# Will this change to a Trainium2 kernel pass its check?

The kernel runs 3 model parts in a row (fnetb, mingru, cerebras) on the 8 cores of one Trainium2 chip. It is written with Tile and Bass and kept as a source tree under src/, which a build step joins into one file. The check builds it, runs it in the instruction-level simulator with the race detector on, and compares the outputs with a reference. The source before the change passes.

## The change

~~~diff
--- a/src/cerebras/intake.py
+++ b/src/cerebras/intake.py
@@ -31,14 +31,14 @@
         c.holds(tick, mem["h_t"], c.bank[h], mem["cols"])
     c.holds(c.pe, *c.names("rows_in", "ident"), c.bank[0], c.bank[1])
     return {j: ready[j] for i in range(3) for j in (i, 6 + i, 3 + i, 9 + i)}
-def flip_others(core, counts):
+def flip_others(core, counts, ready):
     c, mem, out, bank = core, core.mem, core.mem["h_half"], core.bank[0][:, 0:384].rearrange("p (i t) -> p i t", i=6)
     wait(c.PE, c.dve, counts[0])
     wait(c.PE, c.act, counts[1])
     for i in range(6):
         ins = c.PE.matmul(bank[:, i, :], lhsT=mem["rows_in"][64:128, 128 * i : 128 * i + 128], rhs=mem["ident"][64:128, 64:128], start=True, stop=True)
     v = c.pe.by(ins)
-    wait(c.DVE, *c.act.now)
+    waits(c.DVE, ready.values())
     c.DVE.tensor_copy(out[:, :, 0:64], mem["h_t"][:, bass.ds(c.places.first[6], 6), :])
     wait(c.DVE, c.pe, v)
     columns = lambda name: mem["cols"][:, bass.ds(c.places.first[6] + c.columns.first[name], 6)].unsqueeze(2).broadcast_to([128, 6, 64])
--- a/src/cerebras/out.py
+++ b/src/cerebras/out.py
@@ -7,7 +7,7 @@
     wait(c.PE, c.pool, c.sliced)
     c.PE.matmul(out, lhsT=mem["ident"][:], rhs=mem["x_slice"][:], start=True, stop=False)
     c.PE.matmul(out, lhsT=mem["ones"][:], rhs=mem["o_bias"][:], start=False, stop=False)
-    warm(c, 12)
+    warm(c, 40)
     wait(c.PE, *c.links.mix.now)
     for head in range(12):
         g, i = divmod(head, 3)
--- a/src/common/shared.py
+++ b/src/common/shared.py
@@ -4,7 +4,7 @@
     "send": ("act", 12288, (128, 768), BF), "rows": ("act", 13824, (128, 768), BF), "keep": ("act", 15360, (128, 768), BF),
     **{f"recv{e}": ("act", 16896 + 1536 * e, (128, 768), BF) for e in range(4)},
     "stat": ("act", 39424, (128, 8), F32), "raw": ("act", 39456, (128, 12), F32), "spare": ("act", 39520, (128, 8), F32),
-    "recv4": ("act", 33120, (128, 768), BF), "own": ("act", 38528, (128, 2, 128), BF),
+    "recv4": ("act", 34656, (128, 768), BF), "own": ("act", 38528, (128, 2, 128), BF),
     "square_sums": ("act", 39552, (128, 2), F32), "diag": ("act", 13824, (128, 128), BF),
 }
 
--- a/src/plan.py
+++ b/src/plan.py
@@ -29,7 +29,7 @@
     deep, shallow = (lambda: core.stream.keep(DEEP)), (lambda: core.stream.keep(DEPTH))
     rows += [*gates[1:3], shallow, *gates[3:], *keys(2, 4), *y, *o, *keys(4, 7), deep, *gated[:2], *early(0, 2), *keys(7, 10), *gated[2:], shallow]
     rows += [*keys(10, 14), *gated_down, deep, *early(2, 8), shallow, *keys(14, 16), *later(8, 12), ("block sent",), *heads[:2], ("rows sent",)]
-    rows += [*heads[2:], *later(12, 16), *dense[:7]]
-    rows += [("mixed",), lambda: core.stream.cut_at(SHORT), *dense[7:9], ("summed",), lambda: core.stream.cut_at(RUN), *dense[9:]]
+    rows += [*heads[2:], *later(12, 16), *dense[:6]]
+    rows += [("mixed",), lambda: core.stream.cut_at(SHORT), *dense[6:8], ("summed",), lambda: core.stream.cut_at(RUN), *dense[8:]]
     core.stream.list(rows)
 
--- a/src/schedule.py
+++ b/src/schedule.py
@@ -131,7 +131,7 @@
     sums.send(c, 3, blocks.product(c, 0, counts), s=0)
     c.marks["block sent"] = c.sum_sent
     c.stream.pump()
-    c.keys.flip("adadadada")
+    c.keys.flip("adadadadadadad")
     return counts
 def hand_over(c, counts):
     summed = sums.receive(c, 3)
@@ -143,14 +143,13 @@
     wait(c.POOL, c.dve, d)
     row_in, stat_in = c.mem["row_in"], c.mem["stat_in"][:, 0:4]
     own, other = (lambda t: lambda r: t[64 * (r % 2) : 64 * (r % 2) + 64]), (lambda t: lambda r: t[64 - 64 * (r % 2) : 128 - 64 * (r % 2)])
-    c.links.fan_out(c.links.rows, (row_in[0:64], own(rows[:])))
-    c.marks["rows sent"] = c.pool, c.links.fan_out(c.links.others, (row_in[64:128], other(rows[:])))
+    c.marks["rows sent"] = c.pool, c.links.fan_out(c.links.rows, (row_in[0:64], own(rows[:])))
     c.stream.pump()
     counted = norm.stats(c, [rows[:, 0:384], rows[:, 384:768]], cerebras.EPS, True, [(c.act, a), (c.dve, d)], quick=True)
     wait(c.POOL, *counted[1])
     stat = c.mem["stat"][:, 0:4]
     c.links.fan_out(c.links.stats, (stat_in[0:64], own(stat)))
-    v = c.links.fan_out(c.links.others, (stat_in[64:128], other(stat)), await_=(c.links.rows, c.links.stats))
+    v = c.links.fan_out(c.links.others, (row_in[64:128], other(rows[:])), (stat_in[64:128], other(stat)), await_=(c.links.rows, c.links.stats))
     c.holds(c.pool, *c.names("rows", "row_in", "stat", "stat_in"))
     c.holds(c.dve, rows)
     return v
@@ -163,16 +162,16 @@
 def attention(c, arrived):
     mem = c.mem
     c.stream.pump()
-    c.keys.flip("adadadada")
+    c.keys.flip("adad")
     assert c.keys.n == BANKS
     c.stream.pump()
     normalized = intake.normalize(c, [(c.pool, arrived)], slice(0, 64))
-    warm(c, 24)
+    warm(c, 8)
     ready = intake.flip(c, normalized)
     normalized = intake.normalize(c, [c.links.others.now], slice(64, 128))
     warm(c, 6)
     q = heads.query(c, ready)
-    half = intake.flip_others(c, normalized)
+    half = intake.flip_others(c, normalized, ready)
     preload(c, F.Exp)
     scores.cached(c, c.keys, q, 0, 48)
     k = heads.key(c, half)
@@ -191,18 +190,19 @@
     preload(c, F.Sqrt)
     mix.exchange(c, mixed)
     c.stream.pump()
+def dense_part(c):
+    output.exchange(c, output.project(c))
+    c.stream.pump()
+    c.holds(c.pool, *c.parts[0])
     a, d = sums.send(c, 4, blocks.product(c, 1, c.gated))
     c.second_read = [(c.act, a), (c.dve, d)]
-def dense_part(c):
-    output.exchange(c, output.project(c))
+    c.stream.pump()
+    warm(c, 40)
+    ready = widen.flip(c, widen.normalize(c))
+    preload(c, F.Gelu_apprx_tanh)
     blocks.second(c)
-    c.stream.pump()
-    c.holds(c.pool, *c.parts[0])
     wait(c.POOL, *c.dve.now)
     send_rows(c, 1, lambda r: c.mem["keep" if r % 2 else "rows"][:])
-    warm(c, 90)
-    ready = widen.flip(c, widen.normalize(c))
-    preload(c, F.Gelu_apprx_tanh)
     warm(c, 12)
     dense.exchange(c, dense.shares(c, ready))
     c.holds(c.pool, *c.parts[1])
~~~

## Review

The diff moves the tile recv4 from offset 33120 to 34656 in src/common/shared.py. That hunk shows part of one table, so the first question is which other entries of the table lie at 34656 to 36192.

~~~text
$ cat -n src/common/shared.py | sed -n '1,60p'
1	from src.common.arena import BF, F32
2	PLAN = {
3	    "xt0": ("act", 0, (128, 2, 6, 128), BF), "xt1": ("act", 3072, (128, 2, 6, 128), BF), "hidden": ("act", 6144, (128, 12, 256), BF),
4	    "send": ("act", 12288, (128, 768), BF), "rows": ("act", 13824, (128, 768), BF), "keep": ("act", 15360, (128, 768), BF),
5	    **{f"recv{e}": ("act", 16896 + 1536 * e, (128, 768), BF) for e in range(4)},
6	    "stat": ("act", 39424, (128, 8), F32), "raw": ("act", 39456, (128, 12), F32), "spare": ("act", 39520, (128, 8), F32),
7	    "recv4": ("act", 33120, (128, 768), BF), "own": ("act", 38528, (128, 2, 128), BF),
8	    "square_sums": ("act", 39552, (128, 2), F32), "diag": ("act", 13824, (128, 128), BF),
9	}
~~~

Lines 3 to 8 of src/common/shared.py show no other entry between 34656 and 36192 in this table, but "act" is an area that other tables may fill. The hunk's "act" name leads to this grep: which tables place tiles in "act", and at which offsets?

~~~text
$ grep -rnE '"act", ?[0-9]|"act", [a-z]|PLAN|recv4|"recv|recv\{' src
src/common/sums.py:22:    c, out, into = core, core.mem["send"], core.mem[f"recv{e}"]
src/common/sums.py:32:    c, counts, came = core, [], core.mem[f"recv{e}"]
src/common/shared.py:2:PLAN = {
src/common/shared.py:3:    "xt0": ("act", 0, (128, 2, 6, 128), BF), "xt1": ("act", 3072, (128, 2, 6, 128), BF), "hidden": ("act", 6144, (128, 12, 256), BF),
src/common/shared.py:4:    "send": ("act", 12288, (128, 768), BF), "rows": ("act", 13824, (128, 768), BF), "keep": ("act", 15360, (128, 768), BF),
src/common/shared.py:5:    **{f"recv{e}": ("act", 16896 + 1536 * e, (128, 768), BF) for e in range(4)},
src/common/shared.py:6:    "stat": ("act", 39424, (128, 8), F32), "raw": ("act", 39456, (128, 12), F32), "spare": ("act", 39520, (128, 8), F32),
src/common/shared.py:7:    "recv4": ("act", 33120, (128, 768), BF), "own": ("act", 38528, (128, 2, 128), BF),
src/common/shared.py:8:    "square_sums": ("act", 39552, (128, 2), F32), "diag": ("act", 13824, (128, 128), BF),
src/common/consts.py:5:PLAN = {
src/common/columns.py:6:PLAN = {"cols": ("const", 1024, (128, 112), F32), "vecs0": ("const", 1472, (24, 128), BF), "vecs1": ("const", 1728, (84, 128), BF)}
src/fnetb/plan.py:7:    "wide": ("values", LATER + 9216, (128, 768), F32), "gain_row": ("act", 23040, (1, 768), BF), "bias_row": ("act", 24576, (1, 768), BF),
src/plan.py:11:    for table in (consts.PLAN, columns.PLAN, shared.PLAN, fnetb.TENSORS, mingru.TENSORS, cerebras.TENSORS):
src/mingru/plan.py:10:    "step_t": ("act", 35680, (12, 128), F32), "steps_t": ("act", 31584, (96, 2, 128), F32), "picked": ("act", 32608, (96, 128), F32), "opened": ("act", 3072, (128, 2, 256), BF),
src/mingru/blocks.py:27:    c.dve.by(c.DVE.tensor_tensor(mem["keep"][:], mem["send"][:], mem["recv4"][:], op=ADD))
src/mingru/blocks.py:28:    c.holds(c.dve, *c.names("keep", "send", "recv4"))
src/cerebras/plan.py:6:    "row_in": ("act", 16896, (128, 768), BF), "rows_in": ("act", 23040, (128, 768), BF), "stat_in": ("act", 39584, (128, 8), F32),
src/cerebras/plan.py:7:    "h_half": ("act", 10240, (128, 6, 128), BF), "gained": ("act", 1536, (128, 384), F32), "k_out": ("act", 11776, (128, 192), BF),
src/cerebras/plan.py:8:    "k_in": ("act", 18432, (128, 192), BF), "v_out": ("act", 23040, (128, 384), BF), "v_in": ("act", 21696, (64, 384), BF),
src/cerebras/plan.py:9:    "all_mix": ("act", 26112, (128, 8, 192), BF),
src/cerebras/plan.py:10:    "all_x": ("act", 18432, (128, 8, 102), F32), "x_sent": ("act", 29600, (128, 102), F32), "h_t": ("act", 3072, (128, 12, 64), BF), "q_t": ("act", 4608, (128, 192), BF),
src/cerebras/plan.py:11:    "k_t": ("act", 4992, (128, 192), BF), "qk": ("act", 5376, (128, 192), F32), "new_v": ("act", 36608, (64, 384), BF),
src/cerebras/plan.py:12:    "spread": ("act", 37376, (64, 3, 64), BF), "scores": ("act", 0, (128, 192), F32), "weights": ("act", 768, (64, 384), BF),
src/cerebras/plan.py:13:    "fourfold": ("act", 23040, (64, 3, 4, 128), BF), "weights_t": ("act", 34656, (128, 4, 192), BF), "mix_t": ("act", 36192, (128, 192), BF),
src/cerebras/plan.py:14:    "x_own": ("act", 37760, (128, 192), F32), "end_bias": ("act", 30368, (1, 192), BF),
src/cerebras/plan.py:15:    "x_slice": ("act", 30752, (128, 192), BF), "peak": ("act", 31136, (64, 16), F32), "y_own": ("act", 31200, (128, 192), BF),
src/cerebras/plan.py:16:    "wide_rows": ("act", 31584, (128, 1536), BF), "h2_t": ("act", 0, (128, 12, 128), BF), "hidden3": ("act", 3072, (128, 6, 128), BF),
src/cerebras/plan.py:17:    "shares": ("act", 6144, (128, 1536), BF), "came": ("act", 9216, (128, 8, 192), BF),
~~~

The grep and the diff show recv4 moving off the end of wide_rows (31584 plus 3072 is 34656) and onto weights_t (34656, 4*192*2 bytes, to 36192) and step_t (35680). Hazards to settle: recv4 against weights_t, second product order, link counts, row order, scheduling. From the schedule.py hunks: in which order do these steps stand now?

~~~text
$ cat -n src/schedule.py | sed -n '128,207p'
128	    counts = gated.up(c, mem["xt0"], ready)
129	    preload(c, F.Sqrt)
130	    c.stream.pump()
131	    sums.send(c, 3, blocks.product(c, 0, counts), s=0)
132	    c.marks["block sent"] = c.sum_sent
133	    c.stream.pump()
134	    c.keys.flip("adadadada")
135	    return counts
136	def hand_over(c, counts):
137	    summed = sums.receive(c, 3)
138	    rows = c.mem["rows"]
139	    a, d = sums.copy(c, 0, rows, [n for _, n in summed])
140	    c.gated = counts
141	    wait(c.POOL, *c.links.cast.now)
142	    wait(c.POOL, c.act, a)
143	    wait(c.POOL, c.dve, d)
144	    row_in, stat_in = c.mem["row_in"], c.mem["stat_in"][:, 0:4]
145	    own, other = (lambda t: lambda r: t[64 * (r % 2) : 64 * (r % 2) + 64]), (lambda t: lambda r: t[64 - 64 * (r % 2) : 128 - 64 * (r % 2)])
146	    c.links.fan_out(c.links.rows, (row_in[0:64], own(rows[:])))
147	    c.marks["rows sent"] = c.pool, c.links.fan_out(c.links.others, (row_in[64:128], other(rows[:])))
148	    c.stream.pump()
149	    counted = norm.stats(c, [rows[:, 0:384], rows[:, 384:768]], cerebras.EPS, True, [(c.act, a), (c.dve, d)], quick=True)
150	    wait(c.POOL, *counted[1])
151	    stat = c.mem["stat"][:, 0:4]
152	    c.links.fan_out(c.links.stats, (stat_in[0:64], own(stat)))
153	    v = c.links.fan_out(c.links.others, (stat_in[64:128], other(stat)), await_=(c.links.rows, c.links.stats))
154	    c.holds(c.pool, *c.names("rows", "row_in", "stat", "stat_in"))
155	    c.holds(c.dve, rows)
156	    return v
157	def residual(c):
158	    x_slice, row_in = c.mem["x_slice"], c.mem["row_in"]
159	    wait(c.POOL, *c.links.others.now)
160	    columns = lambda r, i: row_in[64 * i : 64 * i + 64, 192 * (r % 4) : 192 * (r % 4) + 192]
161	    c.sliced = c.links.put_in_order(c.links.slices, lambda h: x_slice[64 * h : 64 * h + 64, :], columns)
162	    c.holds(c.pool, row_in, x_slice)
163	def attention(c, arrived):
164	    mem = c.mem
165	    c.stream.pump()
166	    c.keys.flip("adadadada")
167	    assert c.keys.n == BANKS
168	    c.stream.pump()
169	    normalized = intake.normalize(c, [(c.pool, arrived)], slice(0, 64))
170	    warm(c, 24)
171	    ready = intake.flip(c, normalized)
172	    normalized = intake.normalize(c, [c.links.others.now], slice(64, 128))
173	    warm(c, 6)
174	    q = heads.query(c, ready)
175	    half = intake.flip_others(c, normalized)
176	    preload(c, F.Exp)
177	    scores.cached(c, c.keys, q, 0, 48)
178	    k = heads.key(c, half)
179	    pair.send_key(c, k)
180	    residual(c)
181	    scores.cached(c, c.keys, q, 48, 160)
182	    multiplied = scores.multiply(c, q, pair.receive_key(c))
183	    scored = scores.cached(c, c.keys, q, 160, 192)
184	    new = scores.new(c, multiplied)
185	    c.stream.pump()
186	    scored = scores.copy(c, scored)
187	    shared = lambda: pair.send_value(c, heads.value(c))
188	    d, a, spread = weights.rows(c, scored, new, shared)
189	    ready = weights.columns(c, d, a)
190	    mixed = mix.whole(c, ready, spread, lambda: pair.receive_value(c))
191	    preload(c, F.Sqrt)
192	    mix.exchange(c, mixed)
193	    c.stream.pump()
194	    a, d = sums.send(c, 4, blocks.product(c, 1, c.gated))
195	    c.second_read = [(c.act, a), (c.dve, d)]
196	def dense_part(c):
197	    output.exchange(c, output.project(c))
198	    blocks.second(c)
199	    c.stream.pump()
200	    c.holds(c.pool, *c.parts[0])
201	    wait(c.POOL, *c.dve.now)
202	    send_rows(c, 1, lambda r: c.mem["keep" if r % 2 else "rows"][:])
203	    warm(c, 90)
204	    ready = widen.flip(c, widen.normalize(c))
205	    preload(c, F.Gelu_apprx_tanh)
206	    warm(c, 12)
207	    dense.exchange(c, dense.shares(c, ready))
~~~

The grep for recv4 shows sums.py lines 22 and 32 naming a tile recv{e}, and src/mingru/blocks.py lines 27 and 28 naming recv4 itself. From those lines: which semaphores and waits guard a remote write into recv4, and what does a send wait for before it leaves?

~~~text
$ cat -n src/common/sums.py | sed -n '1,50p'
1	from src.common.tick import wait
2	def product(core, s, terms):
3	    c, counts = core, []
4	    for h in (0, 1):
5	        for i, (lhsT, rhs, ready) in enumerate(terms):
6	            if ready:
7	                wait(c.PE, *ready)
8	            ins = c.PE.matmul(c.bank[2 * s + h][:, 0:384], lhsT=lhsT, rhs=rhs(h), start=i == 0, stop=i == len(terms) - 1)
9	        counts.append(c.pe.by(ins))
10	    c.holds(c.pe, c.bank[2 * s], c.bank[2 * s + 1])
11	    return counts
12	def copy(core, s, out, counts):
13	    c = core
14	    wait(c.ACT, c.pe, counts[0])
15	    a = c.act.by(c.ACT.copy(out[:, 0:384], c.bank[2 * s][:, 0:384]))
16	    wait(c.DVE, c.pe, counts[1])
17	    d = c.dve.by(c.DVE.tensor_copy(out[:, 384:768], c.bank[2 * s + 1][:, 0:384]))
18	    c.holds(c.act, out, c.bank[2 * s])
19	    c.holds(c.dve, out, c.bank[2 * s + 1])
20	    return a, d
21	def send(core, e, counts, s=1):
22	    c, out, into = core, core.mem["send"], core.mem[f"recv{e}"]
23	    for eng in (c.ACT, c.DVE):
24	        wait(eng, *c.links.sent.now)
25	    a, d = copy(c, s, out, counts)
26	    wait(c.POOL, c.act, a)
27	    wait(c.POOL, c.dve, d)
28	    c.sum_sent = c.pool, c.links.to_pair(c.links.pair[e], c.links.sent, into[:], out[:])
29	    c.holds(c.pool, into, out)
30	    return a, d
31	def receive(core, e):
32	    c, counts, came = core, [], core.mem[f"recv{e}"]
33	    wait(c.PE, *c.links.pair[e].now)
34	    for h in (0, 1):
35	        ins = c.PE.matmul(c.bank[h][:, 0:384], lhsT=c.mem["ident"][:], rhs=came[:, 384 * h : 384 * h + 384], start=False, stop=True, skip_group_check=True)
36	        counts.append((c.pe, c.pe.by(ins)))
37	    c.holds(c.pe, came, c.mem["ident"], c.bank[0], c.bank[1])
38	    return counts
39	def share(core, e, xt, ready):
40	    c = core
41	    for tick, n in ready:
42	        wait(c.POOL, tick, n)
43	    c.links.to_pair(c.links.shared[e], c.links.lent, xt[:, 1], xt[:, 0])
44	    c.holds(c.pool, xt)
45	    return [ready, [c.links.shared[e].now]]
~~~

The grep for recv4 points to src/mingru/blocks.py lines 27 and 28, and the diff moves blocks.product and blocks.second in schedule.py. The question for this file: what do product and second read and write, in which banks, and which waits do they hold?

~~~text
$ cat -n src/mingru/blocks.py | sed -n '1,40p'
1	from concourse import bass, mybir
2	from src.common import sums
3	from src.common.tick import wait, waits
4	ADD = mybir.AluOpType.add
5	def mark_own(core):
6	    c, own, ident = core, core.mem["own"], core.mem["ident"]
7	    v = c.dve.by(c.DVE.memset(own[:], 0.0))
8	    wait(c.DVE, c.dve, v)
9	    c.dve.by(c.DVE.tensor_copy(own[:].rearrange("p b t -> p (b t)")[:, bass.ds(c.slots[0][0], 128)], ident[:]))
10	    c.holds(c.dve, own, ident)
11	def product(core, b, counts):
12	    c, mem = core, core.mem
13	    w, terms = c.stream.use(*(f"md{k}" for k in range(4))), []
14	    for f in range(8):
15	        rhs = lambda h, f=f: w[f // 2][:, f % 2, 384 * h : 384 * h + 384]
16	        terms.append((mem["hidden"][:, f, 128 * b : 128 * b + 128], rhs, (c.dve, counts[f // 2, 1])))
17	    terms.append((mem["own"][:, b, :], lambda h: mem["keep"][:, 384 * h : 384 * h + 384], c.owned))
18	    done = sums.product(c, b, terms)
19	    c.holds(c.pe, *c.names("hidden", "own", "keep"))
20	    if b:
21	        c.stream.free(*(f"md{k}" for k in range(4)))
22	    return done
23	def second(core):
24	    c, mem = core, core.mem
25	    wait(c.DVE, *c.links.pair[4].now)
26	    waits(c.DVE, c.second_read)
27	    c.dve.by(c.DVE.tensor_tensor(mem["keep"][:], mem["send"][:], mem["recv4"][:], op=ADD))
28	    c.holds(c.dve, *c.names("keep", "send", "recv4"))
~~~

product waits on DVE counts and reads hidden f 0 to 7, keep and own; its banks for b=1 are 2 and 3. hidden f=6,7 (6144+512*6=9216 to 10240) shares bytes with came at 9216. From schedule.py line 207, dense.exchange: who writes came remotely, and what does that write wait for?

~~~text
$ cat -n src/cerebras/dense.py | sed -n '1,70p'
1	from concourse import mybir
2	from src.common import ring
3	from src.common.ready import nudge
4	from src.common.tick import wait
5	from src.cerebras.config import UP_BIAS
6	GELU = mybir.ActivationFunctionType.Gelu_apprx_tanh
7	def up(core, f, ready):
8	    c, mem, bank, order = core, core.mem, ring.take(core, 4 + f % 4), list(ready)
9	    for k in order:
10	        wait(c.PE, *ready[k])
11	        w, first, last = c.stream.by_name[f"cu{k // 2}"].tensor, k == order[0], k == order[-1]
12	        ins = c.PE.matmul(bank[:, 0:128], lhsT=w[:, k % 2, 128 * f : 128 * f + 128], rhs=mem["h2_t"][:, k, :], start=first, stop=last)
13	        if f == 0 and not last:
14	            nudge(c)
15	    wait(c.ACT, c.pe, c.pe.by(ins))
16	    c.act.by(c.ACT.activation(mem["hidden3"][:, f, :], bank[:, 0:128], GELU, bias=c.columns.col(UP_BIAS, f), scale=1.0))
17	    ring.done(c, 4 + f % 4, c.act)
18	    return c.act.n
19	def down(core, f, ready):
20	    c, counts = core, []
21	    w = c.stream.use(f"cd{f}")
22	    wait(c.PE, c.act, ready)
23	    for b in range(4):
24	        ins = c.PE.matmul(c.bank[b][:, 0:384], lhsT=c.mem["hidden3"][:, f, :], rhs=w[:, 384 * b : 384 * b + 384], start=f == 0, stop=f == 5, skip_group_check=True)
25	        counts.append(c.pe.by(ins))
26	    return counts
27	def shares(core, ready):
28	    c, hidden = core, []
29	    c.stream.use(*(f"cu{k}" for k in range(6)))
30	    for f in range(6):
31	        hidden.append(up(c, f, ready))
32	        if f >= 2:
33	            down(c, f - 2, hidden[f - 2])
34	    down(c, 4, hidden[4])
35	    counts = down(c, 5, hidden[5])
36	    c.stream.free(*(f"{n}{k}" for n in ("cu", "cd") for k in range(6)))
37	    c.holds(c.pe, *c.names("h2_t", "hidden3"), *c.bank)
38	    c.holds(c.act, *c.names("hidden3", "cols"))
39	    return counts
40	def exchange(core, counts):
41	    c, out = core, core.mem["shares"]
42	    for b in range(4):
43	        eng, tick = ((c.ACT, c.act), (c.DVE, c.dve))[b % 2]
44	        wait(eng, c.pe, counts[b])
45	        to, bank = out[:, 384 * b : 384 * b + 384], c.bank[b]
46	        tick.by(eng.tensor_copy(to, bank[:, 0:384]) if b % 2 else eng.copy(to, bank[:, 0:384]))
47	        c.holds(tick, out, bank)
48	    wait(c.POOL, *c.links.sent.now)
49	    wait(c.POOL, *c.act.now)
50	    wait(c.POOL, *c.dve.now)
51	    c.links.deal(c.links.shares, c.mem["came"][:], out[:])
52	    c.holds(c.pool, out, c.mem["came"])
53	def total(core):
54	    c, mem, bank = core, core.mem, ring.take(core, 4)
55	    out = bank[:, 0:192]
56	    wait(c.PE, *c.last.now)
57	    c.PE.matmul(out, lhsT=mem["ones"][:], rhs=mem["end_bias"][:], start=True, stop=False)
58	    wait(c.PE, *c.links.shares.now)
59	    for r in range(8):
60	        ins = c.PE.matmul(out, lhsT=mem["ident"][:], rhs=mem["came"][:, r, :], start=False, stop=r == 7)
61	    c.holds(c.pe, *c.names("ones", "end_bias", "ident", "came"), bank)
62	    return c.pe.by(ins)
~~~

The moved product now stands after output.exchange in program order, so the exchange decides what a faster core may already send. From the out.py hunk and schedule.py line 197: what does output.project read and which banks does it use, and what does output.exchange send and wait for?

~~~text
$ cat -n src/cerebras/out.py | sed -n '1,60p'
1	from src.common.arena import BF
2	from src.common.ready import warm
3	from src.common.tick import wait
4	def project(core):
5	    c, mem, out = core, core.mem, core.bank[0][:, 0:192]
6	    w = c.stream.use("co")
7	    wait(c.PE, c.pool, c.sliced)
8	    c.PE.matmul(out, lhsT=mem["ident"][:], rhs=mem["x_slice"][:], start=True, stop=False)
9	    c.PE.matmul(out, lhsT=mem["ones"][:], rhs=mem["o_bias"][:], start=False, stop=False)
10	    warm(c, 12)
11	    wait(c.PE, *c.links.mix.now)
12	    for head in range(12):
13	        g, i = divmod(head, 3)
14	        lhsT = mem["all_mix"][:, 2 * g : 2 * g + 2, :].rearrange("p r (b h) -> p h (r b)", h=3)[:, i]
15	        ins = c.PE.matmul(out, lhsT=lhsT, rhs=w[:, head, :], start=False, stop=head == 11)
16	    v = c.pe.by(ins)
17	    c.stream.free("co")
18	    c.holds(c.pe, *c.names("ident", "x_slice", "ones", "o_bias", "all_mix"), c.bank[0])
19	    return v
20	def exchange(core, summed):
21	    c, mem, x = core, core.mem, core.mem["x_sent"]
22	    out = c.bank[0][:, 0:192]
23	    wait(c.DVE, c.pe, summed)
24	    c.DVE.tensor_copy(x[:, 0:96].bitcast(BF), out)
25	    v = c.dve.by(c.DVE.bn_stats(x[:, 96:102], out))
26	    c.marks["summed"] = c.dve, v
27	    c.dve.by(c.DVE.tensor_copy(mem["x_own"][:], out))
28	    wait(c.POOL, c.dve, v)
29	    c.links.gather(c.links.x, mem["all_x"][:], x[:])
30	    c.holds(c.dve, x, mem["x_own"], c.bank[0])
31	    c.holds(c.pool, x, mem["all_x"])
~~~

The diff puts a second fan_out pair into one call on links.others and changes the value behind c.marks "rows sent". From schedule.py lines 146 to 153 and sums.py line 28: where in src/common are fan_out and the links defined?

~~~text
$ grep -rnE 'def |links\.(others|rows|stats|cast)|await_|self\.(others|rows|stats|cast|pair|sent|mix)\b' src/common
src/common/sums.py:2:def product(core, s, terms):
src/common/sums.py:12:def copy(core, s, out, counts):
src/common/sums.py:21:def send(core, e, counts, s=1):
src/common/sums.py:31:def receive(core, e):
src/common/sums.py:39:def share(core, e, xt, ready):
src/common/flip.py:5:def gained(core, act, out, piece, gain, bias):
src/common/flip.py:11:def flip(core, xt, ready, rows, by, gain, bias=None):
src/common/norm.py:7:def halves(core):
src/common/norm.py:9:def stats(core, pieces, eps, centred, ready=(), keep=None, of="", quick=False):
src/common/norm.py:26:def aggregate(core, raw, eps, centred, of="", quick=False):
src/common/norm.py:41:def quick_root(core, v, eps, centred, of=""):
src/common/norm.py:53:def on_dve(core, out, piece, centred, of=""):
src/common/norm.py:58:def on_act(core, out, piece, centred, of=""):
src/common/norm.py:61:def diagonal(core, ready):
src/common/norm.py:67:def scale(core, pieces, centred, ready, of=""):
src/common/arena.py:6:    def __init__(self, nc):
src/common/arena.py:11:    def place(self, name, region, offset, shape, dtype=BF):
src/common/arena.py:21:    def plan(self, table):
src/common/arena.py:24:    def __getitem__(self, name):
src/common/core.py:7:    def __init__(self, tc, ins, outs):
src/common/core.py:27:    def section(self, name):
src/common/core.py:29:    def holds(self, tick, *tensors):
src/common/core.py:32:    def names(self, *names):
src/common/core.py:35:    def __init__(self, core, name):
src/common/core.py:37:    def __enter__(self):
src/common/core.py:44:    def __exit__(self, *error):
src/common/stream.py:6:def cut(out, source, most):
src/common/stream.py:18:    def __init__(self, name, source, shape, units, at):
src/common/stream.py:22:    def __init__(self, core):
src/common/stream.py:24:        self.rows, self.loads, self.by_name, self.next, self.head, self.issued = [], [], {}, 0, 0, 0
src/common/stream.py:27:    def list(self, rows):
src/common/stream.py:30:                self.rows.append(row)
src/common/stream.py:37:            self.rows.append(load)
src/common/stream.py:40:    def cut_at(self, run):
src/common/stream.py:42:    def keep(self, depth):
src/common/stream.py:44:    def pump(self):
src/common/stream.py:45:        while self.next < len(self.rows) and self.write(self.rows[self.next]):
src/common/stream.py:47:    def write(self, row):
src/common/stream.py:62:    def fly(self, out, source, tensor, free):
src/common/stream.py:73:    def ring_load(self, load):
(101 lines in all)
~~~

dense.py lines 48 to 51 show came dealt after waits on links.sent, ACT and DVE; no wait there names another core's PE. The previous grep found no links class in src/common among 40 of 101 lines. From the calls deal, fan_out, gather and send_rows: where are they defined, and who reads others?

~~~text
$ grep -rnE 'def (deal|fan_out|gather|to_pair|put_in_order|send_rows|section|normalize|reach|expect)\b|links\.(others|shares)|class .*Link|"came"|marks\[' src
src/schedule.py:36:def send_rows(c, i, mine):
src/schedule.py:132:    c.marks["block sent"] = c.sum_sent
src/schedule.py:147:    c.marks["rows sent"] = c.pool, c.links.fan_out(c.links.others, (row_in[64:128], other(rows[:])))
src/schedule.py:153:    v = c.links.fan_out(c.links.others, (stat_in[64:128], other(stat)), await_=(c.links.rows, c.links.stats))
src/schedule.py:159:    wait(c.POOL, *c.links.others.now)
src/schedule.py:172:    normalized = intake.normalize(c, [c.links.others.now], slice(64, 128))
src/common/core.py:27:    def section(self, name):
src/common/stream.py:56:                wait(c.SP, *c.marks[row[0]])
src/common/exchange.py:16:class Links:
src/common/exchange.py:30:    def to_pair(self, arrived, read, theirs, mine):
src/common/exchange.py:37:    def gather(self, arrived, theirs, mine, settle=True, pattern="R p f -> S p R f"):
src/common/exchange.py:45:    def deal(self, arrived, theirs, mine):
src/common/exchange.py:69:    def fan_out(self, arrived, *pieces, await_=()):
src/common/exchange.py:79:    def put_in_order(self, arrived, theirs, mine):
src/cerebras/mix.py:23:    c.marks["mixed"] = c.pe, c.pe.by(ins)
src/cerebras/intake.py:6:def normalize(core, arrived, at):
src/cerebras/widen.py:6:def normalize(core):
src/cerebras/plan.py:17:    "shares": ("act", 6144, (128, 1536), BF), "came": ("act", 9216, (128, 8, 192), BF),
src/cerebras/dense.py:51:    c.links.deal(c.links.shares, c.mem["came"][:], out[:])
src/cerebras/dense.py:52:    c.holds(c.pool, out, c.mem["came"])
src/cerebras/dense.py:58:    wait(c.PE, *c.links.shares.now)
src/cerebras/dense.py:60:        ins = c.PE.matmul(out, lhsT=mem["ident"][:], rhs=mem["came"][:, r, :], start=False, stop=r == 7)
src/cerebras/dense.py:61:    c.holds(c.pe, *c.names("ones", "end_bias", "ident", "came"), bank)
src/cerebras/out.py:26:    c.marks["summed"] = c.dve, v
~~~

The grep places deal, fan_out, gather and to_pair in src/common/exchange.py, and only the two fan_out calls and lines 159 and 172 of schedule.py use links.others. For came against hidden and for the merged others: what does deal wait for before writing remotely, and how does fan_out count?

~~~text
$ cat -n src/common/exchange.py | sed -n '1,80p'
1	from concourse.libnrt import PhysicalAddress
2	from concourse.replica_groups import get_dma_mask_from_physical, logical_to_physical_core_id
3	from src.common.tick import Tick, wait
4	ARMS = 128
5	def route(arm, rank):
6	    there = PhysicalAddress.from_phys(logical_to_physical_core_id(arm.logical - arm.logical % 8 + rank))
7	    return dict(pid=there.pnc, routing_id=there.rid, dma_engine_mask=get_dma_mask_from_physical(arm.pa.phys, there.phys))
8	def engines(to):
9	    return bin(to["dma_engine_mask"]).count("1")
10	def share_out(arm, rank):
11	    to, narrow = route(arm, rank), min(route(arm, r)["dma_engine_mask"] for r in range(8))
12	    if to["dma_engine_mask"] != narrow:
13	        to["dma_engine_mask"] &= ~narrow
14	    assert engines(to) == 8, to
15	    return to
16	class Links:
17	    def __init__(self, core):
18	        tick = lambda name: Tick(core.tc, name, fresh=True)
19	        self.core = core
20	        self.sent, self.lent, self.cast, self.read = (tick(n) for n in ("sent", "lent", "cast", "read"))
21	        self.pair, self.shared = ([tick(f"{n}{e}") for e in range(k)] for n, k in (("pair", 5), ("shared", 3)))
22	        self.ends, self.mix, self.x = (tick(n) for n in ("ends_in", "mix_in", "x_in"))
23	        self.shares = tick("shares_in")
24	        self.rows, self.stats, self.slices = (tick(n) for n in ("rows_in", "stats_in", "slices_in"))
25	        self.others, self.keys, self.news = (tick(n) for n in ("others_in", "keys_in", "news_in"))
26	        self.hello = tick("hello")
27	        self.root = [tick(f"root{i}") for i in range(3)]
28	        self.reads = dict.fromkeys(range(8), 0)
29	        self.waited = dict.fromkeys(range(8), 0)
30	    def to_pair(self, arrived, read, theirs, mine):
31	        c = self.core
32	        for arm in c.POOL.switch_core_id(n=ARMS):
33	            c.POOL.remote_dma(theirs, mine, arrived.sem, read.sem, **route(arm, arm.logical % 8 ^ 1))
34	        arrived.arrives(16)
35	        read.arrives(16)
36	        return c.pool.by(c.POOL.nop())
37	    def gather(self, arrived, theirs, mine, settle=True, pattern="R p f -> S p R f"):
38	        c, G = self.core, self.core.POOL
39	        G.remote_dma_broadcast_einops(theirs, mine, arrived.sem, self.cast.sem, repeat=pattern)
40	        self.cast.arrives(G.remote_dma_broadcast_local_sem_inc)
41	        arrived.arrives(16)
42	        if settle:
43	            wait(G, *self.cast.now)
44	        c.pool.by(G.nop())
45	    def deal(self, arrived, theirs, mine):
46	        c, G = self.core, self.core.POOL
47	        G.remote_dma_broadcast_einops(theirs, mine, arrived.sem, self.cast.sem, rearrange="R p (S f) -> S p R f")
48	        self.cast.arrives(G.remote_dma_broadcast_local_sem_inc)
49	        arrived.arrives(16)
50	        wait(G, *self.cast.now)
51	        c.pool.by(G.nop())
52	    def arms(self, send, landed=None, settle=True):
53	        c, after = self.core, dict(self.reads)
54	        for arm in c.POOL.switch_core_id(n=ARMS):
55	            rank = arm.logical % 8
56	            after[rank] = self.reads[rank] + send(arm, rank)
57	            if landed:
58	                if settle and after[rank] > self.waited[rank]:
59	                    c.POOL.wait_ge(self.read.sem, after[rank])
60	                landed(rank)
61	        self.reads = after
62	        if landed and settle:
63	            self.waited = dict(after)
64	        return c.pool.by(c.POOL.nop())
65	    def transfer(self, arm, rank, arrived, theirs, mine, by=route):
66	        to = by(arm, rank)
67	        self.core.POOL.remote_dma(theirs, mine, arrived.sem, self.read.sem, **to)
68	        return engines(to)
69	    def fan_out(self, arrived, *pieces, await_=()):
70	        G, transfer = self.core.POOL, self.transfer
71	        def send(arm, rank):
72	            to = range(rank, 8, 2) if rank < 2 else ()
73	            return sum(transfer(arm, r, arrived, theirs, mine(r), share_out) for theirs, mine in pieces for r in to)
74	        def landed(rank):
75	            for tick in await_:
76	                G.wait_ge(tick.sem, 8)
77	        arrived.arrives(8 * len(pieces))
78	        return self.arms(send, landed if await_ else None, settle=False)
79	    def put_in_order(self, arrived, theirs, mine):
80	        send = lambda arm, rank: sum(self.transfer(arm, rank, arrived, theirs(rank % 2 ^ i), mine(rank, i)) for i in (0, 1))
~~~

deal (lines 45 to 51) broadcasts came with no permission from receivers; its cast wait concerns the sender. fan_out adds 8 per piece, so others stays at 16. Followed from the links name: which waits on remote arrivals stand anywhere in src, and does any carry the second product's completion to cores outside the pair?

~~~text
$ grep -rnE 'links\.[^ ]*\.now|wait_ge\(|links\.[a-z]+\.sem|remote_dma\(' src
src/schedule.py:50:    c.links.greet(c.table[5].now)
src/schedule.py:141:    wait(c.POOL, *c.links.cast.now)
src/schedule.py:159:    wait(c.POOL, *c.links.others.now)
src/schedule.py:172:    normalized = intake.normalize(c, [c.links.others.now], slice(64, 128))
src/common/sums.py:24:        wait(eng, *c.links.sent.now)
src/common/sums.py:33:    wait(c.PE, *c.links.pair[e].now)
src/common/sums.py:45:    return [ready, [c.links.shared[e].now]]
src/common/flip.py:21:        wait(eng, *c.links.lent.now)
src/common/tick.py:17:        eng.wait_ge(tick.sem, value - tick.base)
src/common/exchange.py:33:            c.POOL.remote_dma(theirs, mine, arrived.sem, read.sem, **route(arm, arm.logical % 8 ^ 1))
src/common/exchange.py:59:                    c.POOL.wait_ge(self.read.sem, after[rank])
src/common/exchange.py:67:        self.core.POOL.remote_dma(theirs, mine, arrived.sem, self.read.sem, **to)
src/common/exchange.py:76:                G.wait_ge(tick.sem, 8)
src/common/exchange.py:81:        return self.arms(send, lambda rank: self.core.POOL.wait_ge(arrived.sem, 32))
src/common/exchange.py:85:        return self.arms(send, lambda rank: G.wait_ge(arrived.sem, 96) if rank == 0 else None)
src/common/exchange.py:92:        self.arms(send, lambda rank: c.POOL.wait_ge(self.hello.sem, 16))
src/mingru/blocks.py:25:    wait(c.DVE, *c.links.pair[4].now)
src/mingru/carry.py:33:    c.ACT.wait_ge(c.links.ends.sem, c.late.count)
src/cerebras/mix.py:31:    waits(c.POOL, [c.links.sent.now, c.links.lent.now])
src/cerebras/mix.py:32:    wait(c.POOL, *c.links.ends.now)
src/cerebras/widen.py:9:        wait(eng, *c.links.x.now)
src/cerebras/dense.py:48:    wait(c.POOL, *c.links.sent.now)
src/cerebras/dense.py:58:    wait(c.PE, *c.links.shares.now)
src/cerebras/out.py:11:    wait(c.PE, *c.links.mix.now)
src/cerebras/pair.py:20:    wait(c.PE, *c.links.keys.now)
src/cerebras/pair.py:40:    wait(c.PE, *c.links.news.now)
~~~

The list shows x.now, pair[4] and shares.now among the awaited arrivals, and in exchange.py line 85 a wait that rank 0 alone makes. x is now sent without a wait for the second product, so x no longer carries another core's second product. Still open: a blocked stream, since md0 to md3 are freed after co is used and marks moved. From stream.py line 56: when do write, use and pump wait or refuse?

~~~text
$ cat -n src/common/stream.py | sed -n '22,100p'
22	    def __init__(self, core):
23	        self.core, self.ticks = core, [Tick(core.tc, f"load{i}") for i in range(DEEP)]
24	        self.rows, self.loads, self.by_name, self.next, self.head, self.issued = [], [], {}, 0, 0, 0
25	        self.flown, self.run, self.depth = [], RUN, DEPTH
26	        self.placed = {}
27	    def list(self, rows):
28	        for row in rows:
29	            if callable(row) or len(row) != 4:
30	                self.rows.append(row)
31	                continue
32	            name, source, shape, units = row
33	            if self.head % UNITS + units > UNITS:
34	                self.head += UNITS - self.head % UNITS
35	            load = Load(name, source, shape, units, self.head)
36	            self.head += units
37	            self.rows.append(load)
38	            self.loads.append(load)
39	            self.by_name[name] = load
40	    def cut_at(self, run):
41	        self.run = run
42	    def keep(self, depth):
43	        self.depth = depth
44	    def pump(self):
45	        while self.next < len(self.rows) and self.write(self.rows[self.next]):
46	            self.next += 1
47	    def write(self, row):
48	        c = self.core
49	        if isinstance(row, Load):
50	            return self.ring_load(row)
51	        if callable(row):
52	            row()
53	            return True
54	        if len(row) == 1:
55	            if row[0] in c.marks:
56	                wait(c.SP, *c.marks[row[0]])
57	            return row[0] in c.marks
58	        if row[4] not in c.free:
59	            return False
60	        self.placed[row[0]] = self.fly(row[3], row[1], row[2], c.free[row[4]])
61	        return True
62	    def fly(self, out, source, tensor, free):
63	        c, raised = self.core, []
64	        for to, piece, run in cut(out, source, self.run):
65	            tick = self.ticks[len(self.flown) % DEEP]
66	            if len(self.flown) >= self.depth:
67	                wait(c.SP, *self.flown[-self.depth])
68	            waits(c.SP, free)
69	            self.flown.append((tick, tick.by(c.SP.dma_start(out=to, in_=piece, max_dma_last_dim=run), 16)))
70	            raised.append(self.flown[-1])
71	            c.holds(tick, tensor)
72	        return raised
73	    def ring_load(self, load):
74	        c, i = self.core, self.issued
75	        over = [x for x in self.loads[:i] if x.at < load.at + load.units - UNITS and x.at + x.units > load.at - UNITS]
76	        if any(x.freed is None for x in over):
77	            return False
78	        load.tensor = c.mem.place(load.name, "ring", load.at % UNITS * UNIT, load.shape)
79	        load.landed = self.fly(load.tensor[:], load.source, load.tensor, [(c.pe, max(x.freed for x in over))] if over else [])
80	        self.issued += 1
81	        return True
82	    def use(self, *names):
83	        loads, last = [self.by_name[name] for name in names], {}
84	        for load in loads:
85	            assert load.tensor is not None, f"{load.name} has not been issued: its place is still taken"
86	            for tick, n in load.landed:
87	                last[tick.name] = max(last.get(tick.name, (tick, 0)), (tick, n), key=lambda pair: pair[1])
88	        waits(self.core.PE, last.values())
89	        return [load.tensor for load in loads] if len(names) > 1 else loads[0].tensor
90	    def free(self, *names):
91	        for name in names:
92	            load = self.by_name[name]
93	            load.freed = self.core.pe.n
94	            self.core.holds(self.core.pe, load.tensor)
~~~

ring_load refuses a place not yet freed, pump retries it, use asserts issue; loads behind md0 to md3 can be written by the pump after the moved product. Whether each earlier key is issued was not shown and stays open. The question is whether the detector reports came against hidden: does any order reach a third core's deal?

## Verdict

1. The change moves blocks.product(c, 1) from before output.project to after output.exchange, moves recv4 to 34656, merges two fan_out calls and shifts marks and key flips.
2. recv4 leaves wide_rows (31584 to 34656) for the place of weights_t. The send now follows project, which waits for mix.now (out.py line 11); the weights_t reads likely precede that, though their lines were not read.
3. fan_out adds 8 per piece, so links.others still ends at 16.
4. The loads behind md0 to md3 can be retried by the pump after the product. The five key flips moved earlier and the changed DVE wait in flip_others stay open.
5. The weightiest risk: product(c, 1) reads hidden for f 0 to 7. Its f=6 and f=7 lie at 6144+512*6=9216 to 10240, inside came, which starts at 9216. Every core writes came on the others through deal, with no permission from the receiver (exchange.py lines 45 to 51).
6. Before, the product preceded project on PE; project's result fed x, and widen.py line 9 waits for x, so a deal followed every core's product.
7. Now x leaves without waiting for the product. pair[4] reaches the pair core alone. The grep of waits also lists one that rank 0 alone makes (exchange.py line 85), whose function was not printed; a wait on rank 0 does not by itself order a deal of another rank. So a deal from a third core other than rank 0 is unordered with the hidden reads: a data race.

Forecast: data race.

## The check

~~~text
tile_stack_fnetb_mingru_cerebras.py: 53 modules, 1889 lines
E   concourse.bass_interp.WorkerRaceCondition: Worker process crashed during simulation: 1 (exit code 1), 2 (exit code 1), 3 (exit code 1), 4 (exit code 1), 5 (exit code 1), 6 (exit code 1), 7 (exit code 1), 8 (exit code 1)
E   Worker 1 raised bass_rust.RaceCondition: Multi-core race on timed_kernel/came_186: prior op issued by core 0, current op issued by core 2 (detected on core 0)
E   WRITE(timed_kernel/came_186) without proper synchronization with prior op READ(timed_kernel/hidden_104) which is core 0 PE instruction #1525, but this WRITE is only synchronized with core 0 PE instructions through #1508.
E   Prior Instruction I-8172 :  PE Matmult out=[dt.float32@bank3_set:[[512, 128], [1, 384]]] in=[dt.bfloat16@timed_kernel/md3_3998_set+1152:[[1536, 128], [1, 384]], dt.bfloat16@timed_kernel/hidden_104_set+1920:[[3072, 128], [1, 128]]] start_tensor_calc=False stop_tensor_calc=False tile_size=(128, 128) tile_position=(0, 0)  layer=timed_kernel
E   Current Instruction I-9098 :  PL RemoteDMABroadcastHostgenTriggerAnt wait:S[dve]>=184 out=[dt.bfloat16@timed_kernel/came_186_set:[[1536, 128], [1, 1536]]] in=[dt.bfloat16@timed_kernel/shares_185_set:[[1536, 128], [1, 1536]]] contiguous_bytes=384 remote_sem=140 remote_sem_name=shares_in local_sem_update=SyncUpdate(sync_type='semaphore', id=127, ant_name='cast', update_mode='sem-add-imm', update_value=16, update_reg=None) src_stride_d=384 src_stride_i=262144 src_stride_j=0 dst_stride_s=384 dst_stride_i=262144 dst_stride_j=0 dim_i=128 dim_j=1 dst_shared=False cce=0 cce_dtype=0 replica_group_size=8 port_peer_only=False  layer=timed_kernel
E   Prior READ AP: PhysicalAccessPattern(ap=[[3072, 128], [1, 128]], offset=1920, dtype=dt.bfloat16, dynamic_ap_info=None, memref='timed_kernel/hidden_104', memsetref='timed_kernel/hidden_104_set', shape_register=None, bass_ap=None)
E   Current WRITE AP: PhysicalAccessPattern(ap=[[1536, 128], [1, 192]], offset=384, dtype=dt.bfloat16, dynamic_ap_info=None, memref='timed_kernel/came_186', memsetref='timed_kernel/came_186_set', shape_register=None, bass_ap=None)
E   Shadow view of prior READ:432
E   Shadow view of current WRITE:2281
E   Prior Instruction Traceback:
E     File "test_sim_stack_fnetb_mingru_cerebras.py", line 1161, in test_tile_stack_fnetb_mingru_cerebras
E       _rtest()
E     File "test_sim_stack_fnetb_mingru_cerebras.py", line 867, in test_tile_stack_fnetb_mingru_cerebras
E       _ret = tile_stack_fnetb_mingru_cerebras_kernel(tc, ins, outs)
E     File "src/main.py:17, in tile_stack_fnetb_mingru_cerebras_kernel
E       schedule__run(tc, ins, outs)
E     File "src/schedule.py:26, in schedule__run
E       schedule__dense_part(c)
E     File "src/schedule.py:197, in schedule__dense_part
E       a, d = common_sums__send(c, 4, mingru_blocks__product(c, 1, c.gated))
E     File "src/mingru/blocks.py:18, in mingru_blocks__product
E       done = common_sums__product(c, b, terms)
E     File "src/common/sums.py:8, in common_sums__product
E       ins = c.PE.matmul(c.bank[2 * s + h][:, 0:384], lhsT=lhsT, rhs=rhs(h), start=i == 0, stop=i == len(terms) - 1)
E   Current Instruction Traceback:
E     File "test_sim_stack_fnetb_mingru_cerebras.py", line 1161, in test_tile_stack_fnetb_mingru_cerebras
E       _rtest()
E     File "test_sim_stack_fnetb_mingru_cerebras.py", line 867, in test_tile_stack_fnetb_mingru_cerebras
E       _ret = tile_stack_fnetb_mingru_cerebras_kernel(tc, ins, outs)
E     File "src/main.py:17, in tile_stack_fnetb_mingru_cerebras_kernel
E       schedule__run(tc, ins, outs)
E     File "src/schedule.py:26, in schedule__run
E       schedule__dense_part(c)
E     File "src/schedule.py:207, in schedule__dense_part
E       cerebras_dense__exchange(c, cerebras_dense__shares(c, ready))
E     File "src/cerebras/dense.py:51, in cerebras_dense__exchange
E       c.links.deal(c.links.shares, c.mem["came"][:], out[:])
E     File "src/common/exchange.py:47, in deal
E       G.remote_dma_broadcast_einops(theirs, mine, arrived.sem, self.cast.sem, rearrange="R p (S f) -> S p R f")
E     File "concourse/bass.py", line 830, in remote_dma_broadcast_einops
E   (The other workers' errors are in this exception's `raised`, and on stderr.)
1 failed
~~~

## Finding the cause

The output answers the open question: core 2's write of came on core 0 is unordered with core 0's product reading hidden. The tables show all_mix at 26112 with exactly the size of came. From came and all_mix: who uses these tiles, and which table lines place anything by an expression near 26112?

~~~text
$ grep -rnE 'all_mix|"came"|\("act", [A-Z]|^ *(LATER|UNITS?|DEEP|RUN|SHORT|DEPTH|TENSORS)\b.*=|"(act|values|ring|const|keys)"' src
src/common/arena.py:3:REGION = {"const": (0, 7168), "keys": (7168, 49152), "values": (56320, 49152), "ring": (105472, 67584), "act": (173056, 39744)}
src/common/core.py:11:        self.pe, self.act, self.dve, self.pool = (Tick(tc, n) for n in ("pe", "act", "dve", "pool"))
src/common/stream.py:3:UNIT, UNITS, DEPTH, DEEP = 1536, REGION["ring"][1] // 1536, 6, 9
src/common/stream.py:4:RUN, SHORT = 1536, 512
src/common/stream.py:78:        load.tensor = c.mem.place(load.name, "ring", load.at % UNITS * UNIT, load.shape)
src/common/shared.py:3:    "xt0": ("act", 0, (128, 2, 6, 128), BF), "xt1": ("act", 3072, (128, 2, 6, 128), BF), "hidden": ("act", 6144, (128, 12, 256), BF),
src/common/shared.py:4:    "send": ("act", 12288, (128, 768), BF), "rows": ("act", 13824, (128, 768), BF), "keep": ("act", 15360, (128, 768), BF),
src/common/shared.py:5:    **{f"recv{e}": ("act", 16896 + 1536 * e, (128, 768), BF) for e in range(4)},
src/common/shared.py:6:    "stat": ("act", 39424, (128, 8), F32), "raw": ("act", 39456, (128, 12), F32), "spare": ("act", 39520, (128, 8), F32),
src/common/shared.py:7:    "recv4": ("act", 34656, (128, 768), BF), "own": ("act", 38528, (128, 2, 128), BF),
src/common/shared.py:8:    "square_sums": ("act", 39552, (128, 2), F32), "diag": ("act", 13824, (128, 128), BF),
src/common/consts.py:6:    "ident32": ("const", 0, (128, 128), F32), "ident": ("const", 512, (128, 128), BF), "ones": ("const", 1984, (1, 128), BF), "hello": ("const", 2240, (16, 16), BF),
src/common/consts.py:7:    "eps": ("const", 7008, (128, 2), F32),
src/common/columns.py:6:PLAN = {"cols": ("const", 1024, (128, 112), F32), "vecs0": ("const", 1472, (24, 128), BF), "vecs1": ("const", 1728, (84, 128), BF)}
src/fnetb/plan.py:2:LATER = 24576
src/fnetb/plan.py:3:TENSORS = {
src/fnetb/plan.py:4:    "cos_t": ("values", 0, (128, 2, 1024), BF), "sin_t": ("values", 4096, (128, 2, 1024), BF), "x_cols": ("values", 8192, (128, 8, 384), BF),
src/fnetb/plan.py:5:    "angles": ("values", 14336, (128, 8, 512), BF), "x_rows": ("values", LATER, (128, 768), BF), "mixed": ("values", LATER + 3072, (128, 3, 512), BF),
src/fnetb/plan.py:6:    "gain_rows": ("values", LATER + 6144, (128, 768), BF), "bias_rows": ("values", LATER + 7680, (128, 768), BF),
src/fnetb/plan.py:7:    "wide": ("values", LATER + 9216, (128, 768), F32), "gain_row": ("act", 23040, (1, 768), BF), "bias_row": ("act", 24576, (1, 768), BF),
src/fnetb/plan.py:8:    "down_bias": ("const", 2304, (1, 768), BF),
src/plan.py:16:    ins, values = core.ins, core.mem["values"]
src/mingru/plan.py:2:LATER = 24576
src/mingru/plan.py:3:TENSORS = {
src/mingru/plan.py:4:    "state": ("values", LATER, (128, 6, 256), F32), "product": ("values", LATER + 6144, (128, 6, 256), F32),
src/mingru/plan.py:5:    "decay": ("values", LATER + 12288, (128, 4, 128), F32), "drop": ("values", LATER + 14336, (128, 4, 128), F32),
src/mingru/plan.py:6:    "feed": ("values", LATER + 16384, (128, 4, 128), F32), "side": ("values", LATER + 18432, (128, 6, 256), BF),
src/mingru/plan.py:7:    "last": ("values", LATER + 22528, (128, 2, 12), F32),
src/mingru/plan.py:8:    "step": ("values", LATER + 22624, (128, 12), F32), "carries": ("values", LATER + 23072, (128, 48), F32),
src/mingru/plan.py:9:    "carry": ("values", LATER + 23328, (128, 2, 6), F32), "joined": ("values", LATER + 23392, (128, 2, 48), F32),
src/mingru/plan.py:10:    "step_t": ("act", 35680, (12, 128), F32), "steps_t": ("act", 31584, (96, 2, 128), F32), "picked": ("act", 32608, (96, 128), F32), "opened": ("act", 3072, (128, 2, 256), BF),
src/mingru/plan.py:11:    "forget_bias": ("const", 5376, (128, 12), F32), "out_bias": ("const", 3840, (1, 768), BF),
src/cerebras/mix.py:20:                lhsT, rhs = mem["values"][:, q, 128 * s : 128 * s + 128], mem["weights_t"][:, s, 4 * q : 4 * q + 4]
src/cerebras/mix.py:26:    c.holds(c.pe, *c.names("new_v", "spread", "values", "weights_t"), out)
src/cerebras/mix.py:34:    c.links.gather(c.links.mix, mem["all_mix"][:], mem["mix_t"][:], settle=False)
src/cerebras/mix.py:35:    c.holds(c.pool, mem["mix_t"], mem["all_mix"])
src/cerebras/plan.py:2:TENSORS = {
src/cerebras/plan.py:3:    "v_bias": ("const", 5440, (1, 384), BF), "o_bias": ("const", 6208, (1, 192), BF), "ones32": ("const", 6592, (128, 1), F32),
src/cerebras/plan.py:4:    "quarter": ("const", 6624, (128, 192), BF),
src/cerebras/plan.py:5:    "flipped_keys": ("keys", 0, (128, 192, 128), BF), "values": ("values", 0, (128, 48, 512), BF),
(58 lines in all)
~~~

The table lines show all_mix as the tile at 26112 to 29184; fourfold ends at 26112 and x_sent starts at 29600. That output stopped at 40 of 58 lines, so uses after src/cerebras/plan.py line 5 were cut. Is any access to all_mix left besides mix.py line 34 and the reads in out.py?

~~~text
$ grep -rnE all_mix src
src/cerebras/mix.py:34:    c.links.gather(c.links.mix, mem["all_mix"][:], mem["mix_t"][:], settle=False)
src/cerebras/mix.py:35:    c.holds(c.pool, mem["mix_t"], mem["all_mix"])
src/cerebras/plan.py:9:    "all_mix": ("act", 26112, (128, 8, 192), BF),
src/cerebras/out.py:14:        lhsT = mem["all_mix"][:, 2 * g : 2 * g + 2, :].rearrange("p r (b h) -> p h (r b)", h=3)[:, i]
src/cerebras/out.py:18:    c.holds(c.pe, *c.names("ident", "x_slice", "ones", "o_bias", "all_mix"), c.bank[0])
~~~

The place at 26112 depends on how the arena treats overlapping tiles in one region. From arena.py, listed in the earlier grep of src/common: does place or plan refuse an overlap, and what does it do with a second tile at the same offset?

~~~text
$ cat -n src/common/arena.py | sed -n '1,40p'
1	from concourse import mybir
2	BF, F32 = mybir.dt.bfloat16, mybir.dt.float32
3	REGION = {"const": (0, 7168), "keys": (7168, 49152), "values": (56320, 49152), "ring": (105472, 67584), "act": (173056, 39744)}
4	END = 212800
5	class Arena:
6	    def __init__(self, nc):
7	        self.nc, self.base = nc, -(-nc.sbuf_base // 32) * 32
8	        nc.alloc_sbuf_tensor("arena", [128, END], mybir.dt.uint8)
9	        self.banks = [nc.alloc_psum_tensor(f"bank{i}", [128, 512], F32) for i in range(8)]
10	        self.at = {}
11	    def place(self, name, region, offset, shape, dtype=BF):
12	        start, size = REGION[region]
13	        n = 2 if dtype == BF else 4
14	        for d in shape[1:]:
15	            n *= d
16	        assert offset + n <= size, (name, offset + n, size)
17	        assert offset % 32 == 0, name
18	        t = self.nc.alloc_sbuf_tensor_at(name, list(shape), dtype, offset=self.base + start + offset)
19	        self.at[name] = t
20	        return t
21	    def plan(self, table):
22	        for name, row in table.items():
23	            self.place(name, *row)
24	    def __getitem__(self, name):
25	        return self.at[name]
~~~

A patch should not uncover a second fault in the moved steps. widen now runs between the product and second, so its tiles and waits matter. From widen.py line 9: what do normalize and flip read and write, and which banks do they use?

~~~text
$ cat -n src/cerebras/widen.py | sed -n '1,60p'
1	from src.common import norm
2	from src.common.arena import BF
3	from src.common.flip import gained
4	from src.common.tick import wait
5	from src.cerebras.config import EPS, MLP_BIAS, MLP_GAIN
6	def normalize(core):
7	    c, mem, x, rows = core, core.mem, core.mem["all_x"], core.mem["wide_rows"]
8	    for eng in (c.DVE, c.ACT):
9	        wait(eng, *c.links.x.now)
10	    ready = norm.aggregate(c, x[:, :, 96:102], EPS, True, quick=True)
11	    wait(c.ACT, *ready[1])
12	    wait(c.DVE, *ready[0])
13	    ready = []
14	    for j, (scale, tick) in enumerate([(norm.on_dve, c.dve)] * 3 + [(norm.on_act, c.act)]):
15	        to = rows[:, 384 * j : 384 * j + 384].rearrange("p (r d) -> p r d", r=2)
16	        ready.append((tick, scale(c, to, x[:, 2 * j : 2 * j + 2, 0:96].bitcast(BF), True)))
17	    for tick in (c.dve, c.act):
18	        c.holds(tick, x, rows, mem["stat"])
19	    return ready
20	def flip(core, ready):
21	    c, mem, flipped, came = core, core.mem, {}, {}
22	    for j in (0, 3, 1, 2):
23	        wait(c.PE, *ready[j])
24	        for i in range(3):
25	            at = 384 * j + 128 * i
26	            ins = c.PE.matmul(c.bank[j][:, 128 * i : 128 * i + 128], lhsT=mem["wide_rows"][:, at : at + 128], rhs=mem["ident"][:], start=True, stop=True)
27	        flipped[j] = c.pe.by(ins)
28	    for j in (0, 3, 1, 2):
29	        eng, tick = (c.ACT, c.act) if j >= 2 else (c.DVE, c.dve)
30	        wait(eng, c.pe, flipped[j])
31	        for i in range(3):
32	            k = 3 * j + i
33	            ins = gained(c, j >= 2, mem["h2_t"][:, k, :], c.bank[j][:, 128 * i : 128 * i + 128], c.columns.col(MLP_GAIN, k), c.columns.col(MLP_BIAS, k))
34	            came[k] = (tick, tick.by(ins))
35	        c.holds(tick, mem["h2_t"], mem["cols"], c.bank[j])
36	    c.holds(c.pe, *c.names("wide_rows", "ident"), *c.bank[0:4])
37	    return {k: came[k] for pair in zip((9, 10, 11, 6, 7, 8), range(6)) for k in pair}
~~~

The lines show that place checks the region's end and 32-byte alignment; no line compares tiles. all_mix is written at mix.py line 34 and read at out.py line 14, before x leaves. widen waits for x before rows and flips. The remaining question is whether came at 26112 passes the check.

The message names core 2's broadcast write of came on core 0 against core 0's PE matmul reading hidden. hidden for f=6 and f=7 lies at 6144+512*6=9216 to 10240, and came begins at 9216. Before the change, blocks.product(c, 1) ran on PE before output.project, so the x that widen.normalize awaits at widen.py line 9 also vouched for that read. The change places the product after output.exchange in dense_part; x no longer waits for it, and deal in dense.py line 51 asks no receiver. Core 2 is synchronized with core 0's PE through #1508, while the read is #1525. Bytes 26112 to 29184 belong to all_mix, whose reads in output.project precede x, so a write that follows x is ordered there.

~~~diff
--- a/src/cerebras/plan.py
+++ b/src/cerebras/plan.py
@@ -14,7 +14,7 @@
     "x_own": ("act", 37760, (128, 192), F32), "end_bias": ("act", 30368, (1, 192), BF),
     "x_slice": ("act", 30752, (128, 192), BF), "peak": ("act", 31136, (64, 16), F32), "y_own": ("act", 31200, (128, 192), BF),
     "wide_rows": ("act", 31584, (128, 1536), BF), "h2_t": ("act", 0, (128, 12, 128), BF), "hidden3": ("act", 3072, (128, 6, 128), BF),
-    "shares": ("act", 6144, (128, 1536), BF), "came": ("act", 9216, (128, 8, 192), BF),
+    "shares": ("act", 6144, (128, 1536), BF), "came": ("act", 26112, (128, 8, 192), BF),
 }
 def by_fours(source):
     return source.rearrange("b h s e -> (b h s e)").rearrange("(q p x) -> p q x", p=128, x=512)
~~~

The check will likely pass: came then shares its bytes with all_mix, every arrival and read of which on a core precedes that core's x, and each deal follows x. The moved product and the shorter path to x stay as the change set them.

~~~text
tile_stack_fnetb_mingru_cerebras.py: 53 modules, 1889 lines
Relative error of output 0 in the simulator: 3.646e-03
Relative error of output 1 in the simulator: 6.559e-03
Relative error of output 2 in the simulator: 7.595e-03
1 passed
~~~

## Why

The change places blocks.product(c, 1) in src/schedule.py after output.exchange. There DVE waits for the PE count of project's last matmul, so a core's x no longer vouches for the product's PE reads of hidden. Core 2 awaits links.x in src/cerebras/widen.py, and deal then writes came on core 0 without a permission from it. RaceCondition names that pair: the write was synchronized with core 0's PE only through #1508, the read being #1525. Read and write both start at byte 9984 of the act region (6144+2*1920, 9216+2*384). Moving came alone to 26112, the place of all_mix, made the check pass with the product still late. In these versions, came held where the PE reads of hidden or all_mix under it preceded x, and raced where hidden's reads followed x.

Read before the verdict: src/common/shared.py:1-60, src/schedule.py:128-207, src/common/sums.py:1-50, src/mingru/blocks.py:1-40, src/cerebras/dense.py:1-70, src/cerebras/out.py:1-60, src/common/exchange.py:1-80, src/common/stream.py:22-100.
